# Will this change to a Trainium2 kernel pass its check?

The kernel runs 3 model parts in a row (qformer, siglip, santa) on the 8 cores of one Trainium2 chip. It is written with Tile and Bass and kept as a source tree under src/, which a build step joins into one file. The check builds it, runs it in the instruction-level simulator with the race detector on, and compares the outputs with a reference. The source before the change passes.

## The change

~~~diff
--- a/src/santa/layer.py
+++ b/src/santa/layer.py
@@ -29,25 +29,21 @@
     k.x.gather("t_mix", p.mix_all[:], p.mix_give[:])
 def out_half(k, p):
     nc, ones, ident = k.nc, k.consts.ones, k.consts.ident
-    res = p.res_got[:].rearrange("p c (b i) -> p (c b) i", i=2)
-    mix = p.mix_all[:].rearrange("p c (b h) -> p (c b) h", h=16)
-    ps = [k.arena.bank(i)[0:96, 0:128] for i in range(2)]
-    for i in range(2):
-        with Section(k, f"t_out{i}") as s:
-            if not i:
-                s.dve.meet(*p.y, 0, 1)
-                s.pe.meet(*p.w_o, 0, 1)
-                for j in range(2):
-                    nc.tensor.matmul(ps[j], lhsT=ones[0:1, 0:96], rhs=p.rows[:, 128 + 128 * j : 256 + 128 * j], start=True, stop=False)
-                    nc.tensor.matmul(ps[j], lhsT=res[:, :, j], rhs=ident[:], start=False, stop=False)
-                warm(k, 6)
-            for h in range(16):
-                ins = nc.tensor.matmul(ps[i], lhsT=mix[:, :, h], rhs=p.w_o[h // 8][:, h % 8, 128 * i : 128 * i + 128], start=False, stop=h == 15)
-            s.dve.wait(s.pe.did(ins))
-            s.dve.did(nc.vector.tensor_copy(p.y[i][:], ps[i]))
-        k.x.gather(f"t_y{i}", p.y_all[i][:], p.y[i][:])
+    with Section(k, "t_out") as s:
+        s.dve.meet(p.y, 0)
+        s.pe.meet(*p.w_o, 0)
+        ps = k.arena.bank(0)[0:96, 0:256]
+        nc.tensor.matmul(ps, lhsT=ones[0:1, 0:96], rhs=p.rows[:, 128:384], start=True, stop=False)
+        res = p.res_got[:].rearrange("p c (b i) -> p (c b) i", i=2)
+        for i in range(2):
+            nc.tensor.matmul(ps[:, 128 * i : 128 * i + 128], lhsT=res[:, :, i], rhs=ident[:], start=False, stop=False)
+        warm(k, 6)
+        mix = p.mix_all[:].rearrange("p c (b h) -> p (c b) h", h=16)
+        for h in range(16):
+            ins = nc.tensor.matmul(ps, lhsT=mix[:, :, h], rhs=p.w_o[h // 8][:, h % 8, :], start=False, stop=h == 15)
+        s.dve.wait(s.pe.did(ins))
+        s.dve.did(nc.vector.tensor_copy(p.y[:], ps))
+    k.x.gather("t_y", p.y_all[:], p.y[:])
 def store(k, p, out):
-    halves = out.rearrange("b (s i c) -> i b s c", s=8, i=2)
-    for i in range(2):
-        k.nc.sync.dma_start(out=halves[i], in_=p.y_all[i][:])
+    k.nc.sync.dma_start(out=out.rearrange("b (s c) -> b s c", s=8), in_=p.y_all[:])
 
--- a/src/santa/plan.py
+++ b/src/santa/plan.py
@@ -20,7 +20,7 @@
         self.ones80 = p("t_ones80", [128, 81], BF)
         self.diag = p("t_diag", [128, 3, 64], BF)
         self.mix_give, self.mix_all = p("t_mix_give", [128, 192], BF), p("t_mix_all", [128, 8, 192], BF)
-        self.y, self.y_all = ([p(f"t_{n}{i}", [96, *more, 128], BF) for i in range(2)] for n, more in (("y", ()), ("y_all", (8,))))
+        self.y, self.y_all = p("t_y", [96, 256], BF), p("t_y_all", [96, 8, 256], BF)
     def shared(self):
-        return [self.res_got, *self.h.all, self.q_got, self.mix_all, *self.y_all]
+        return [self.res_got, *self.h.all, self.q_got, self.mix_all, self.y_all]
 
--- a/src/schedule.py
+++ b/src/schedule.py
@@ -69,7 +69,7 @@
     p, s, t = QformerPlan(m), SiglipPlan(m), SantaPlan(m)
     with tc.manual_schedule():
         halves = [*p.x, p.y, *s.x, s.y, t.h]
-        names = ["k", "v", "mix0", "mix1", "y0", "s_mix", "y1", "t_res", "t_q", "t_mix", "t_y0", "t_y1", *[n for h in halves for n in h.names()]]
+        names = ["k", "v", "mix0", "mix1", "y0", "s_mix", "y1", "t_res", "t_q", "t_mix", "t_y", *[n for h in halves for n in h.names()]]
         k.x = Exchanges(k, names, [*p.shared(), *s.shared(), *t.shared(), k.y0_all, k.y1_all])
         setup(k, p)
         qformer_load.first(k, p, st)
@@ -102,15 +102,13 @@
         siglip.attention(k, s)
         st.after(s.mix_got)
         siglip_load.down_weights(k, s, st)
-        st.after(s.mix_got)
-        santa_load.half(k, st, "w_q", t.w_q, 0, k.nc.scalar)
+        santa_load.half(k, st, "w_q", t.w_q, 0)
         siglip.out(k, s)
         st.after(s.x[1].all[1])
         for name, tensor in (("k_past", t.k_nat), ("v_past", t.v_nat)):
             santa_load.cache(k, name, tensor, st)
         santa_load.loads(k, t, st, ("w_k", "w_v"))
-        st.after(s.x[1].all[1])
-        santa_load.half(k, st, "w_q", t.w_q, 1, k.nc.scalar)
+        santa_load.half(k, st, "w_q", t.w_q, 1)
         siglip.ffn(k, s)
         santa.turn_keys(k, t)
         st.after(s.y.got[1])
~~~

## Review

The change merges two output halves in santa/layer.py into one tile and one exchange, and moves w_q loads to another queue with fewer waits in schedule.py. How does schedule.py as it stands set up the memory regions, semaphores and exchanges?

~~~text
$ cat -n src/schedule.py | sed -n '1,80p'
1	from src.common.arena import BF, F32, Arena
2	from src.common.attend import Scratch
3	from src.common.consts import Consts
4	from src.common.exchange import Exchanges
5	from src.common.lines import Section
6	from src.common.norm import Norm
7	from src.common.rows_out import natural, store
8	from src.common.setup import more_vectors, setup
9	from src.common.stream import Stream
10	from src.common.warm import Warm
11	from src.common.vectors import Columns, Stack
12	from src.qformer import layer as qformer
13	from src.qformer import load as qformer_load
14	from src.qformer.plan import Plan as QformerPlan
15	from src.santa import layer as santa
16	from src.santa import load as santa_load
17	from src.santa import residual as santa_residual
18	from src.santa.plan import Plan as SantaPlan
19	from src.siglip import layer as siglip
20	from src.siglip import load as siglip_load
21	from src.siglip import residual as siglip_residual
22	from src.siglip.pack import pack
23	from src.siglip.plan import Plan as SiglipPlan
24	class Memory:
25	    def __init__(self, a):
26	        self.kept = a.region("kept", 25 * 1024)
27	        self.early = a.region("early", 42752)
28	        self.outs = a.region("outs", 24576)
29	        self.siglip = a.region("siglip", 29120)
30	        self.siglip_out = a.region("siglip_out", 20736)
31	        self.work = a.region("work", 62 * 1024)
32	        self.last = self.work.again(36 * 1024)
33	class State:
34	    def __init__(self, tc, ins, outs):
35	        self.tc, self.nc, self.ins, self.outs = tc, tc.nc, ins, outs
36	        self.arena = Arena(self.nc)
37	        self.memory = m = Memory(self.arena)
38	        put = m.kept.put
39	        self.sems = {n: tc.alloc_semaphore("line_" + n) for n in ("pe", "act", "dve", "pool")}
40	        self.eye_sem, self.setup_sem, self.v_row_sem = (tc.alloc_semaphore(n) for n in ("eye", "setup", "v_row"))
41	        self.vector_sems = [tc.alloc_semaphore(f"vectors{i}") for i in range(3)]
42	        self.consts, self.norm, self.attn = Consts(self, put), Norm(put), Scratch(put)
43	        self.stack, self.stack2, self.stack3, self.stack4 = (Stack(put, f"stack{i}", n) for i, n in enumerate((3, 19, 39, 100)))
44	        columns = Columns(self.stack, self.stack2, self.stack3, self.stack4)
45	        self.col, self.wide = columns.col, columns.wide
46	        self.stream, self.warm = Stream(self), Warm(put, BF)
47	        self.x_sems = [tc.alloc_semaphore(f"x{i}") for i in range(3)]
48	        self.w_sems = [tc.alloc_semaphore(f"w{i}") for i in range(4)]
49	        self.y0_all = self.nc.dram_tensor("y0_all", [256, 768], BF)
50	        self.y1_all = self.nc.dram_tensor("y1_all", [256, 1152], BF)
51	        self.w_rest = self.nc.dram_tensor("w_rest", [128, 1152], BF)
52	def between(k, p, s):
53	    with Section(k, "q_end") as sec:
54	        a = qformer.close(k, sec, p)
55	        siglip_residual.enter(k, sec, s, p.y0T, a)
56	    s.x[0].send(k)
57	    natural(k, "y0_rows", p.y0T, p.y0, 6, (3,))
58	    k.x.gather_rows("y0", k.y0_all[:, :], p.y0[:], behind=s.x[0].all[1])
59	def last(k, s, t):
60	    with Section(k, "s_end") as sec:
61	        santa_residual.enter(k, sec, t, s.y1T, siglip.close(k, sec, s))
62	    t.h.send(k)
63	    k.x.scatter("t_res", t.res_got[:], t.res_give[:].rearrange("p (s f) -> p s f", s=8))
64	    natural(k, "y1_rows", s.y1T, s.y1, 9, (4, 5))
65	    k.x.gather_rows("y1", k.y1_all[:, :], s.y1[:], behind=t.h.all[1])
66	def run(tc, ins, outs):
67	    k = State(tc, ins, outs)
68	    m, st = k.memory, k.stream
69	    p, s, t = QformerPlan(m), SiglipPlan(m), SantaPlan(m)
70	    with tc.manual_schedule():
71	        halves = [*p.x, p.y, *s.x, s.y, t.h]
72	        names = ["k", "v", "mix0", "mix1", "y0", "s_mix", "y1", "t_res", "t_q", "t_mix", "t_y0", "t_y1", *[n for h in halves for n in h.names()]]
73	        k.x = Exchanges(k, names, [*p.shared(), *s.shared(), *t.shared(), k.y0_all, k.y1_all])
74	        setup(k, p)
75	        qformer_load.first(k, p, st)
76	        qformer.self_half(k, p)
77	        st.after(p.mix_got[0])
78	        qformer_load.cross(k, p, st)
79	        qformer_load.later_vectors(k, k.stack3)
80	        more_vectors(k, "vectors3", k.nc.sync, k.vector_sems[1], k.stack3)
~~~

Lines 1 to 80 showed the memory regions, four w semaphores, three x semaphores, and the exchange names with t_y0 and t_y1 at line 72; the load and layer order after line 80 was not shown. What follows from line 81?

~~~text
$ cat -n src/schedule.py | sed -n '81,150p'
81	        qformer.first_out(k, p)
82	        extra = [*siglip_load.vectors(k, k.stack4), *santa_load.vectors(k, t, k.stack4)]
83	        more_vectors(k, "vectors4", k.nc.sync, k.vector_sems[2], k.stack4, extra)
84	        siglip_load.out_rest(k, st)
85	        qformer.cross_queries(k, p)
86	        st.after(p.v)
87	        qformer_load.late(k, p, st)
88	        qformer.cross_half(k, p)
89	        st.after(p.mix_got[1])
90	        qformer_load.ffn_weights(k, p, st)
91	        qformer.second_out(k, p)
92	        st.after(p.x[1].all[1])
93	        siglip_load.loads(k, s, st)
94	        qformer.ffn(k, p)
95	        pack(k, s)
96	        st.after(p.y.got[1])
97	        siglip_load.out_weights(k, s, st, slice(0, 4))
98	        between(k, p, s)
99	        st.after(s.x[0].all[1])
100	        siglip_load.out_weights(k, s, st, slice(4, 8))
101	        siglip_load.up_weights(k, s, st)
102	        siglip.attention(k, s)
103	        st.after(s.mix_got)
104	        siglip_load.down_weights(k, s, st)
105	        st.after(s.mix_got)
106	        santa_load.half(k, st, "w_q", t.w_q, 0, k.nc.scalar)
107	        siglip.out(k, s)
108	        st.after(s.x[1].all[1])
109	        for name, tensor in (("k_past", t.k_nat), ("v_past", t.v_nat)):
110	            santa_load.cache(k, name, tensor, st)
111	        santa_load.loads(k, t, st, ("w_k", "w_v"))
112	        st.after(s.x[1].all[1])
113	        santa_load.half(k, st, "w_q", t.w_q, 1, k.nc.scalar)
114	        siglip.ffn(k, s)
115	        santa.turn_keys(k, t)
116	        st.after(s.y.got[1])
117	        santa_load.half(k, st, "w_o", t.w_o, 0)
118	        last(k, s, t)
119	        store(k, k.outs[0], k.y0_all)
120	        santa.queries_half(k, t)
121	        st.after(t.q_got)
122	        santa_load.half(k, st, "w_o", t.w_o, 1)
123	        santa.attention_half(k, t)
124	        store(k, k.outs[1], k.y1_all)
125	        santa.out_half(k, t)
126	        santa.store(k, t, outs[2])
127	        k.x.close()
~~~

How does Stream in src/common/stream.py choose the default queue and semaphore, and how long does a wait set by after last?

~~~text
$ cat -n src/common/stream.py | sed -n '1,80p'
1	SLOTS = 8
2	RUN = 768
3	def chunks(n, run=RUN):
4	    parts = -(-n // run)
5	    cuts = [n * i // parts for i in range(parts + 1)]
6	    return [slice(a, b) for a, b in zip(cuts, cuts[1:])]
7	class Stream:
8	    def __init__(self, k):
9	        self.k, self.turn, self.gate = k, 0, None
10	        self.ring = [k.tc.alloc_semaphore(f"ring{i}") for i in range(SLOTS)]
11	    def load(self, tensor, *parts, reads=(), run=RUN, queue=None):
12	        sem, queue = self.ring[self.turn % SLOTS], queue or self.k.nc.sync
13	        self.turn += 1
14	        gate, self.gate = self.gate, None
15	        tensors = [t[:] for t in (tensor, gate, *reads) if t is not None]
16	        pieces = [(v[..., c], x[..., c]) for v, x in parts for c in chunks(v.shape[-1], run)]
17	        with self.k.tc.tile_critical(name=f"load{self.turn}", done={(sem, 16 * len(pieces)): tensors}):
18	            if gate is not None:
19	                queue.keepalive_nop([queue.lower_ap(gate[:])])
20	            for view, source in pieces:
21	                queue.dma_start(out=view, in_=source).then_inc(sem, 16)
22	    def after(self, buffer):
23	        self.gate = buffer
~~~

Stream lines 11 to 22 showed that load defaults to nc.sync, takes the ring semaphores in turn, and uses a gate for one load. The changed w_q halves therefore lose their own gate. Which region and offsets does w_q take in SantaPlan?

~~~text
$ cat -n src/santa/plan.py | sed -n '1,60p'
1	from src.common.arena import BF, F32
2	from src.common.halves import Gathered
3	CUTS = (0, 8, 16)
4	class Plan:
5	    def __init__(self, m):
6	        p = m.early.again().put
7	        self.w_k, self.w_v = p("t_w_k", [128, 16, 128], BF), p("t_w_v", [128, 16, 128], BF)
8	        self.w_q, self.w_o = ([p(f"t_{n}{i}", [128, 8, 256], BF) for i in range(2)] for n in ("w_q", "w_o"))
9	        p = m.kept.put
10	        self.rows = p("t_rows", [1, 128 + 256], BF)
11	        p = m.outs.again().put
12	        self.k_nat, self.v_nat = p("t_k_nat", [80, 12, 4, 128], BF), p("t_v_nat", [81, 12, 4, 128], BF)
13	        p = m.last.put
14	        self.kT = p("t_kT", [128, 12, 321], BF)
15	        self.res_give, self.res_got = p("t_res_give", [128, 16 * 12], BF), p("t_res_got", [128, 8, 24], BF)
16	        self.h = Gathered(p, "t_h", CUTS, 12)
17	        self.q_give, self.q_got = p("t_q_give", [128, 8, 24], BF), p("t_q_got", [128, 16, 24], BF)
18	        self.v_new = p("t_v_new", [12, 128], BF)
19	        self.pT = p("t_pT", [81, 4, 192], BF)
20	        self.ones80 = p("t_ones80", [128, 81], BF)
21	        self.diag = p("t_diag", [128, 3, 64], BF)
22	        self.mix_give, self.mix_all = p("t_mix_give", [128, 192], BF), p("t_mix_all", [128, 8, 192], BF)
23	        self.y, self.y_all = ([p(f"t_{n}{i}", [96, *more, 128], BF) for i in range(2)] for n, more in (("y", ()), ("y_all", (8,))))
24	    def shared(self):
25	        return [self.res_got, *self.h.all, self.q_got, self.mix_all, *self.y_all]
~~~

SantaPlan put w_q at line 8 in the early region, again. Hazards to settle: stale early bytes under w_q, sync queue order, PSUM bank sharing and matmul width. How does Arena track overlapping tensors, offsets and banks?

~~~text
$ cat -n src/common/arena.py | sed -n '1,80p'
1	from concourse import mybir
2	BF = mybir.dt.bfloat16
3	F32 = mybir.dt.float32
4	SIZE = {BF: 2, F32: 4}
5	SLAB = 206 * 1024
6	class Arena:
7	    def __init__(self, nc):
8	        self.nc = nc
9	        self.base = (nc.sbuf_base + 31) // 32 * 32
10	        self.slab = nc.alloc_sbuf_tensor("slab", [128, SLAB], mybir.dt.uint8)
11	        self.top = 0
12	        self.psum = [nc.alloc_psum_tensor(f"bank{i}", [128, 512], F32) for i in range(8)]
13	        self.tensors = {t.name: t for t in self.psum}
14	    def at(self, name, shape, dtype, offset):
15	        n = SIZE[dtype]
16	        for s in shape[1:]:
17	            n *= s
18	        end = offset + (n + 31) // 32 * 32
19	        assert end <= SLAB, f"{name} ends at {end}, past the slab"
20	        t = self.nc.alloc_sbuf_tensor_at(name, list(shape), dtype, offset=self.base + offset)
21	        self.tensors[t.name] = t
22	        return t, end
23	    def region(self, name, size):
24	        r = Region(self, name, self.top, size)
25	        self.top += size
26	        assert self.top <= SLAB, f"{name} ends at {self.top}"
27	        return r
28	    def bank(self, i, dtype=F32):
29	        ap = self.psum[i][:]
30	        return ap if dtype == F32 else ap.bitcast(dtype)
31	class Region:
32	    def __init__(self, arena, name, start, size):
33	        self.arena, self.name, self.start, self.size, self.top = arena, name, start, size, start
34	    def put(self, name, shape, dtype):
35	        t, self.top = self.arena.at(name, shape, dtype, self.top)
36	        assert self.top <= self.start + self.size, f"{name} ends at {self.top - self.start} of {self.size} in {self.name}"
37	        return t
38	    def again(self, offset=0):
39	        return Region(self.arena, self.name, self.start + offset, self.size - offset)
~~~

Arena lines 12 to 39 showed plain offset placement, 32-byte rounding, an assert on region size, and eight banks of 512 F32; nothing in those lines records who owned bytes before. The changed out_half calls s.dve.meet(p.y, 0) and s.pe.meet(*p.w_o, 0). What do meet, wait and did in src/common/lines.py do with these arguments?

~~~text
$ cat -n src/common/lines.py | sed -n '1,80p'
1	import re
2	class Line:
3	    def __init__(self, engine, sem, psum):
4	        self.engine, self.sem, self.psum, self.n = engine, sem, psum, 0
5	    def did(self, ins):
6	        ins.then_inc(self.sem, 1)
7	        self.n += 1
8	        return self, self.n
9	    def wait(self, *marks):
10	        for line, n in marks:
11	            self.engine.wait_ge(line.sem, n)
12	    def meet(self, *tensors):
13	        tensors = [self.psum[t] if isinstance(t, int) else t for t in tensors]
14	        self.engine.clobber_nop([self.engine.lower_ap(t[:]) for t in tensors])
15	    def settle(self):
16	        if self.n:
17	            self.engine.wait_ge(self.sem, self.n)
18	class Section:
19	    def __init__(self, k, name):
20	        self.k, self.name, self.done, self.handed = k, name, {}, set()
21	        nc, psum = k.nc, k.arena.psum
22	        engines = {"pe": nc.tensor, "act": nc.scalar, "dve": nc.vector, "pool": nc.gpsimd}
23	        self.pe, self.act, self.dve, self.pool = (Line(e, k.sems[n], psum) for n, e in engines.items())
24	        self.lines = self.pe, self.act, self.dve, self.pool
25	    def hand(self, tensor, *marks):
26	        tensor = self.k.arena.psum[tensor] if isinstance(tensor, int) else tensor
27	        for line, n in marks:
28	            self.done.setdefault((line.sem, n), []).append(tensor[:])
29	        self.handed.add(tensor.name)
30	    def counted(self, sem, total, *tensors):
31	        self.done[(sem, total)] = [t[:] for t in tensors]
32	        self.handed.update(t.name for t in tensors)
33	    def __enter__(self):
34	        self.guard = self.k.tc.tile_critical(name=self.name, done=self.done)
35	        self.guard.__enter__()
36	        return self
37	    def __exit__(self, kind, value, trace):
38	        if kind is None:
39	            tensors = self.k.arena.tensors
40	            for line in self.lines:
41	                if not line.n:
42	                    continue
43	                body = " ".join(str(i) for i in self.k.nc.cur_bb.bb.instructions if str(i.engine) == str(line.engine.engine))
44	                named = dict.fromkeys(re.findall(r"sym_ap\(([^)]*)\)", body))
45	                rest = [tensors[n][:] for n in named if n in tensors and n not in self.handed]
46	                self.done.setdefault((line.sem, line.n), []).extend(rest)
47	        return self.guard.__exit__(kind, value, trace)
~~~

Lines 12 to 14, in class Line, and lines 39 to 46, in class Section, showed that meet is a clobber on the named tensors and the exit marks the arena tensors that each counting engine named, unless they were handed, as done at its count. The w_q halves load into the early region with no gate in the changed schedule. Which qformer tensors share bytes 8192 to 16384 of early with w_q?

~~~text
$ cat -n src/qformer/plan.py | sed -n '1,60p'
1	from src.common.arena import BF, F32
2	from src.common.attend import Rings
3	from src.common.halves import Gathered, Scattered
4	SELF = Rings(rows=(0, 1), shifted=(2, 3), sums=(5,), outputs=(4,))
5	CROSS = Rings(rows=(0, 1), shifted=(2, 3), sums=(5,), outputs=(4, 6))
6	MEMORY = (6, 5)
7	CUTS = (0, 3, 6)
8	class Plan:
9	    def __init__(self, m):
10	        p = m.early.put
11	        self.x_nat = [p("x_nat0", [96, 768], BF), p("x_nat1", [80, 768], BF), p("x_nat2", [80, 768], BF)]
12	        self.x_own = p("x_own", [32, 768], BF)
13	        self.mem_nat = p("mem_nat", [128, 1408], BF)
14	        self.w_ck, self.w_cv = ([p(f"{n}{half}", [128, 11, 384], BF) for half in (0, 1)] for n in ("w_ck", "w_cv"))
15	        p = m.outs.put
16	        self.w_o, self.w_co = (p(n, [128, 8, 768], BF) for n in ("w_o", "w_co"))
17	        p = m.kept.put
18	        self.y0T = p("y0T", [128, 6, 32], BF)
19	        self.y0 = p("y0", [32, 768], BF)
20	        p = m.work.put
21	        self.w_q, self.w_k, self.w_v, self.w_cq = (p(n, [128, 6, 128], BF) for n in ("w_q", "w_k", "w_v", "w_cq"))
22	        self.w_up = p("w_up", [128, 6, 384], BF)
23	        self.w_down = p("w_down", [128, 3, 768], BF)
24	        self.xT = p("xT", [128, 6, 256], BF)
25	        self.memT = p("memT", [128, 11, 128], BF)
26	        self.row_v, self.rows = p("q_row_v", [1, 128], BF), p("q_rows", [1, 768 * 2], BF)
27	        self.masked_bias = p("masked_bias", [128, 2], F32)
28	        self.qz = p("qz", [128, 3, 128], BF)
29	        self.kT = p("kT", [128, 8, 128], BF)
30	        self.v = p("v", [128, 8, 128], BF)
31	        self.kT_self = p("kT_self", [128, 256], BF)
32	        self.v_self = p("v_self", [128, 2, 128], BF)
33	        self.k_give, self.v_give = p("k_give", [128, 8, 128], BF), p("v_give", [128, 8, 128], BF)
34	        self.mix_give = p("mix_give", [128, 8, 32], BF)
35	        self.mix_got = [p(f"mix_got{n}", [128, 8, 32], BF) for n in (0, 1)]
36	        self.xb = p("xb", [128, 6, 32], F32)
37	        self.r = p("r", [128, 6, 32], F32)
38	        x0 = Gathered(p, "x0", CUTS, 32)
39	        self.x = [x0, Gathered(p, "x1", CUTS, 32, x0.give)]
40	        self.hid = p("hid", [128, 3, 256], BF)
41	        self.y = Scattered(p, "y", (0, 4, 6))
42	    def shared(self):
43	        return [self.kT, self.v, *self.mix_got, *self.x[0].all, *self.x[1].all, *self.y.got]
~~~

By the plan lines, w_q0 and w_q1 span early bytes 8192 to 16384, over mem_nat (6144 to 8960) and w_ck0 (8960 to 17408) of the qformer. Stream.load calls tile_critical with a done map and only a gate nop when set. Which pages describe tile_critical and its automatic waits?

~~~text
$ grep -rnE 'tile_critical|clobber_nop|keepalive_nop' docs
(library or docs, not printed)
~~~

The grep pointed to docs/trainium-docs/programming-models/02-tile.md lines 118 to 180 on critical sections. What waits and orders does Tile add with a done map?

~~~text
$ cat -n docs/trainium-docs/programming-models/02-tile.md | sed -n '116,186p'
(library or docs, not printed)
~~~

The page showed that with a done map Tile delays an instruction of the body until prior uses of its tensors are over, that at a body's edges it orders aliases (shared bytes placed by alloc_sbuf_tensor_at under different names) as it orders overlapping accesses, and that an increment of a listed semaphore, unless it comes from another core, is held until the count of the section before is complete, so the gate is not the w_q guard. Which code in src reads or hands mem_nat and w_ck, the earlier owners of w_q bytes, and which uses counted or hand?

~~~text
$ grep -rnE 'w_ck|mem_nat|\.hand\(|\.counted\(' src
src/common/setup.py:11:            s.counted(sem, 16, t)
src/common/setup.py:14:        s.hand(c.ones, a)
src/common/setup.py:15:        s.hand(k.warm.source, b)
src/common/setup.py:22:            s.counted(sem, 16, t)
src/common/setup.py:26:        s.counted(k.setup_sem, 16 * len(k.stack.parts), k.stack.raw)
src/common/setup.py:31:        s.counted(k.vector_sems[0], 16 * len(k.stack2.parts), k.stack2.raw)
src/common/setup.py:41:        s.counted(sem, 16 * len(parts), stack.raw, *[t for t, *_ in extra])
src/common/ffn.py:16:    s.hand(hid, marks[-1])
src/common/ffn.py:36:    s.hand(y.give[i], *marks)
src/qformer/self_attention.py:34:    s.hand(p.mix_give, a)
src/qformer/layer.py:41:        s.hand(p.v_give, (s.act, s.act.n))
src/qformer/inputs.py:12:    s.hand(p.xT, a)
src/qformer/plan.py:13:        self.mem_nat = p("mem_nat", [128, 1408], BF)
src/qformer/plan.py:14:        self.w_ck, self.w_cv = ([p(f"{n}{half}", [128, 11, 384], BF) for half in (0, 1)] for n in ("w_ck", "w_cv"))
src/qformer/memory.py:9:        ps, ins = turn_blocks(k, [p.mem_nat[:, 128 * j : 128 * j + 128] for j in range(lo, hi)], bank, 128)
src/qformer/memory.py:17:        w, col = p.w_ck[at // 384], at % 384
src/qformer/memory.py:25:    s.hand(MEMORY[b], a)
src/qformer/load.py:33:    st.load(p.mem_nat, (p.mem_nat[:], k.ins["qformer_mem"][:, :]))
src/qformer/load.py:35:    half(k, st, "w_ck", p.w_ck, 0)
src/qformer/load.py:38:    half(k, st, "w_ck", p.w_ck, 1)
src/qformer/cross_attention.py:14:    s.hand(p.mix_give, a)
src/qformer/residual.py:14:        s.hand(give, dve.did(nc.vector.tensor_tensor(give[:], part, wide(bias, 32, lo, hi), ALU.add)))
src/santa/layer.py:14:        s.counted(dma, 16 * 12, p.v_nat, p.v_new)
src/santa/projections.py:33:    s.hand(p.q_give, *marks)
src/santa/attention.py:53:    s.hand(p.mix_give, a)
src/santa/residual.py:11:        s.hand(give, s.dve.did(nc.vector.tensor_tensor(give[:], part, wide("t_b_a", 12, lo, hi), ALU.add)))
src/santa/residual.py:19:    s.hand(p.res_give, a)
src/siglip/layer.py:36:            s.hand(bank, marks[bank])
src/siglip/attention.py:54:    s.hand(p.mix_give, a)
src/siglip/attention.py:55:    s.hand(p.ext_give, a)
src/siglip/residual.py:10:        s.hand(give, s.dve.did(k.nc.vector.tensor_tensor(give[:], part, k.wide(bias, 32, lo, hi), ALU.add)))
~~~

That list showed mem_nat and w_ck read in src/qformer/memory.py at lines 9 and 17, and not handed under those names. The moved loads write their bytes from the sync queue instead of the scalar one. Which engines read those two tensors, and which section counts end the reads?

~~~text
$ cat -n src/qformer/memory.py | sed -n '1,40p'
1	from src.common.matmul import chain
2	from src.common.turn import turn_blocks
3	from src.common.warm import BANK
4	from src.qformer.plan import MEMORY
5	def starts(c):
6	    return c // 2 * 192 + c % 2 * 64
7	def turn(k, s, p):
8	    for bank, (lo, hi) in ((MEMORY[0], (0, 8)), (BANK, (8, 11))):
9	        ps, ins = turn_blocks(k, [p.mem_nat[:, 128 * j : 128 * j + 128] for j in range(lo, hi)], bank, 128)
10	        a = s.pe.did(ins)
11	        s.dve.wait(a)
12	        s.dve.did(k.nc.vector.tensor_copy(p.memT[:, lo:hi, :], ps))
13	def keys(k, s, p, b, tiles):
14	    nc, ps = k.nc, k.arena.bank(MEMORY[b])
15	    for t in tiles:
16	        at, here = starts(4 * b + t), ps[:, 128 * t : 128 * t + 128]
17	        w, col = p.w_ck[at // 384], at % 384
18	        chain(nc, here, [(w[:, j, col : col + 128], p.memT[:, j, :]) for j in range(11)], stop=False)
19	        ins = nc.tensor.matmul(here, lhsT=p.rows[:, at : 128 + at], rhs=k.consts.ones[0:1, :], start=False, stop=True)
20	    return s.pe.did(ins)
21	def keys_out(k, s, p, b, ready):
22	    s.act.wait(ready)
23	    ps = k.arena.bank(MEMORY[b])
24	    a = s.act.did(k.nc.scalar.copy(p.k_give[:, 4 * b : 4 * b + 4, :], ps.rearrange("p (s r) -> p s r", r=128)))
25	    s.hand(MEMORY[b], a)
26	def values(k, s, p, b):
27	    nc = k.nc
28	    ps = k.arena.bank(MEMORY[b])[:, 0:384]
29	    chain(nc, ps, [(p.memT[:, j, :], p.w_cv[b][:, j, :]) for j in range(11)], stop=False)
30	    a = s.pe.did(nc.tensor.matmul(ps, lhsT=k.consts.ones[0:1, :], rhs=p.rows[:, 768 + 384 * b : 1152 + 384 * b], start=False, stop=True))
31	    give = p.v_give[:].rearrange("p (j e) c -> p j e c", e=2)
32	    s.act.wait(a)
33	    for e in range(2):
34	        s.act.did(nc.scalar.copy(give[:, 2 * b : 2 * b + 2, e, :], ps.rearrange("p (j c) -> p j c", c=192)[:, :, 64 * e : 64 * e + 128]))
~~~

src/qformer/memory.py lines 9 to 30 put mem_nat and w_ck reads in turn_blocks and matmuls whose section counts are PE marks, so the w_q side is settled. The PSUM side of out_half now writes bank 0 over 256 columns after attention. Which reader and marks does src/santa/attention.py leave on bank 0?

~~~text
$ cat -n src/santa/attention.py | sed -n '1,70p'
1	from concourse import mybir
2	from src.common.matmul import chain
3	from src.santa.config import SCALE
4	from src.santa.keys import TILES
5	ALU = mybir.AluOpType
6	ACT = mybir.ActivationFunctionType
7	def run(k, s, p):
8	    nc, ones, ident = k.nc, k.consts.ones, k.consts.ident
9	    pe, act, dve = s.pe, s.act, s.dve
10	    maxes, recip = k.attn.maxes, k.attn.recip[:, 0:192]
11	    q = lambda b, n: p.q_got[:].rearrange("p r (h b) -> p (r h) b", b=12)[:, 0:n, b]
12	    turned = []
13	    for u in range(3):
14	        ps = k.arena.bank(u)[:, 0:321]
15	        for i in range(4):
16	            b = 4 * u + i
17	            ins = nc.tensor.matmul(ps[32 * i : 32 * i + 32, :], lhsT=q(b, 32), rhs=p.kT[:, b, :], start=True, stop=True)
18	        a = pe.did(ins)
19	        dve.wait(a)
20	        top = maxes[:, u : u + 1]
21	        a = dve.did(nc.vector.tensor_reduce(top, ps, mybir.AxisListType.X, ALU.max))
22	        dve.wait(a)
23	        heads = ident[:].rearrange("p (b h) -> p b h", h=32)[:, :, 0:16]
24	        out = p.diag[:, u, :].rearrange("p (b h) -> p b h", h=16)
25	        turned.append(dve.did(nc.vector.tensor_scalar(out, heads, top, -1.0, ALU.mult, ALU.mult)))
26	    pairs = [k.arena.bank(3 + i)[0 : 80 + i, 0:384].rearrange("p (i c) -> p i c", i=2) for i in range(2)]
27	    for u in range(3):
28	        pe.wait(turned[u])
29	        for i, at, rows in TILES:
30	            ps, one = pairs[i // 2][:, i % 2, :], p.ones80 if i == 2 else ones
31	            width = 80 + i // 2
32	            nc.tensor.matmul(ps[:, 64 * u : 64 * u + 64], lhsT=one[:, 0:width], rhs=p.diag[:, u, :], start=u == 0 and i % 2 == 0, stop=False)
33	            for b in range(4 * u, 4 * u + 4):
34	                last = b == 11 and i % 2
35	                ins = nc.tensor.matmul(ps[0:rows, 16 * b : 16 * b + 16], lhsT=p.kT[:, b, at : at + rows], rhs=q(b, 16), start=False, stop=bool(last))
36	            if u == 2 and i % 2:
37	                a = pe.did(ins)
38	                act.wait(a)
39	                a = act.did(nc.scalar.activation(p.pT[0:width, i - 1 : i + 1, :], pairs[i // 2], ACT.Exp, scale=SCALE))
40	    pe.wait(a)
41	    total, o = k.arena.bank(5)[:, 0:192], k.arena.bank(6)[:, 0:192]
42	    a = pe.did(chain(nc, total, [(ones[0:rows, :], p.pT[0:rows, i, :]) for i, _, rows in TILES]))
43	    act.wait(a)
44	    a = act.did(nc.scalar.activation(recip, total, ACT.Ln))
45	    act.wait(a)
46	    r = act.did(nc.scalar.activation(recip, recip, ACT.Exp, scale=-1.0))
47	    for b in range(12):
48	        here = slice(16 * b, 16 * b + 16)
49	        ins = chain(nc, o[:, here], [(p.v_nat[0:rows, b, i, :], p.pT[0:rows, i, here]) for i, _, rows in TILES])
50	    a = pe.did(ins)
51	    dve.wait(a, r)
52	    a = dve.did(nc.vector.tensor_tensor(p.mix_give[:], o, recip, ALU.mult))
53	    s.hand(p.mix_give, a)
~~~

attention.py lines 13 to 25 left bank 0 read by DVE under counted marks. Limits on the broadcast were not seen and stay open with small weight. Does the changed kernel pass?

## Verdict

1. The change merges two t_y sends and y tiles into one, uses bank 0 over 256 columns, and moves both w_q loads from the scalar queue to sync without their own gates.
2. w_q bytes: w_q covers early bytes 8192 to 16384, over mem_nat (6144 to 8960) and w_ck0 (8960 to 17408). The gate did not decide this: by the Tile page, tensors placed by alloc_sbuf_tensor_at on shared bytes under different names are aliases, and their accesses are ordered at the edges of a body with a done map. memory.py reads them by PE, and Section exit lists tensors at its PE count.
3. Sync order: down_weights and the k_past cache load take the same gates ahead of the w_q halves, and load defaults to nc.sync. The ring turn order is unchanged, and an increment of a listed ring semaphore by this core is held until the count of the section before on it is complete. No cycle was found.
4. w_q use: load lists each half at its ring value.
5. PSUM: 256 F32 fit the 512 of bank 0. Attention's bank 0 read is under DVE counts, and out_half meets bank 0 on PE and DVE.
6. Store: column s*256 + i*128 + c is kept.
7. Weighing most: an unseen limit on the 512-byte row broadcast, open; siglip's y1 rows of 2304 bytes make failure unlikely. It likely passes.

Forecast: passes.

## The check

~~~text
tile_stack_qformer_siglip_santa.py: 43 modules, 1445 lines
Relative error of output 0 in the simulator: 3.465e-03
Relative error of output 1 in the simulator: 4.517e-03
Relative error of output 2 in the simulator: 5.242e-03
1 passed
~~~

## What the pass rests on

The answer was passes, and the run gave 1 passed with output 2 at 5.242e-03. The merged out_half keeps one DVE wait on one PE count for all 256 columns of bank 0. Does the check fail, and with which error, when that wait goes while the PE increment stays?

In the changed out_half, s.dve.wait(s.pe.did(ins)) is the wait between the last of the 16 mix matmuls on PE and the DVE copy of bank 0 into p.y. The Tile page says Tile adds no waits between instructions of one body, and the meets of both engines come ahead of these matmuls. Without it nothing printed holds the copy behind them, so DVE can copy bank 0 while PE still accumulates there, and the race detector should report the copy against the matmuls.

~~~diff
--- a/src/santa/layer.py
+++ b/src/santa/layer.py
@@ -41,7 +41,7 @@
         mix = p.mix_all[:].rearrange("p c (b h) -> p (c b) h", h=16)
         for h in range(16):
             ins = nc.tensor.matmul(ps, lhsT=mix[:, :, h], rhs=p.w_o[h // 8][:, h % 8, :], start=False, stop=h == 15)
-        s.dve.wait(s.pe.did(ins))
+        s.pe.did(ins)
         s.dve.did(nc.vector.tensor_copy(p.y[:], ps))
     k.x.gather("t_y", p.y_all[:], p.y[:])
 def store(k, p, out):
~~~

The build likely succeeds and the simulator run likely stops with a RaceCondition between the DVE tensor_copy that reads bank 0 and a PE matmul that writes bank 0 in section t_out.

~~~text
tile_stack_qformer_siglip_santa.py: 43 modules, 1445 lines
E   concourse.bass_interp.WorkerRaceCondition: Worker process crashed during simulation: 1 (exit code 1), 2 (exit code 1), 3 (exit code 1), 4 (exit code 1), 5 (exit code 1), 6 (exit code 1), 7 (exit code 1), 8 (exit code 1)
E   Worker 1 raised bass_rust.PsumBankConflict: PSUM bank conflict (core 0): PE WRITE(bank0) and the earlier DVE READ(bank0) both use PSUM bank 0, partitions 0-31, and nothing orders them: the earlier instruction is DVE instruction #136 and engine PE is only synchronized with DVE instructions through #135. Two engines may not access one 2048-byte PSUM bank within the same 32-partition quadrant at the same time, reads included and whether or not their bytes overlap (here partitions 0-95 on DVE and 0-95 on PE): the bank is one single-ported RAM per partition and the hardware does not arbitrate. On trn2 the NEFF runs to completion and NRT reports TRAINIUM_NC_ERROR_TYPE_PSUM_COLLISION (NRT_EXEC_COMPLETED_WITH_ERR, code 1004), a colliding read can return corrupted data and a colliding Activation or DVE write is mostly dropped; measured for every pairing of a PE write, an Activation read or write and a DVE read or write in one block, clean across quadrants and across banks. Order the two with a semaphore wait, or put them on different banks. (neuron-cc's scheduler fences such pairs, in a p
E   Prior Instruction I-2497 : DVE TensorCopy wait:S[DMAHOSTGEN1_88]>=112 out=[dt.bfloat16@timed_kernel/t_y_215_set:[[256, 96], [1, 256]]] in=[dt.float32@bank0_set:[[512, 96], [1, 256]]]  update:S[line_dve]++1 layer=timed_kernel
E   Current Instruction I-2472 :  PE Matmult wait:S[line_pe]>=123 out=[dt.float32@bank0_set:[[512, 96], [1, 256]]] in=[dt.bfloat16@timed_kernel/t_rows_197_set+128:[[384, 1], [1, 256]], dt.bfloat16@timed_kernel/ones_96_set:[[128, 1], [1, 96]]] start_tensor_calc=True stop_tensor_calc=False tile_size=(32, 128) tile_position=(0, 0)  layer=timed_kernel
E   Prior READ AP: PhysicalAccessPattern(ap=[[512, 96], [1, 256]], offset=0, dtype=dt.float32, dynamic_ap_info=None, memref='bank0', memsetref='bank0_set', shape_register=None, bass_ap=None)
E   Current WRITE AP: PhysicalAccessPattern(ap=[[512, 96], [1, 256]], offset=0, dtype=dt.float32, dynamic_ap_info=None, memref='bank0', memsetref='bank0_set', shape_register=None, bass_ap=None)
E   Prior Instruction Traceback:
E     File "test_sim_stack_qformer_siglip_santa.py", line 1161, in test_tile_stack_qformer_siglip_santa
E       _rtest()
E     File "test_sim_stack_qformer_siglip_santa.py", line 867, in test_tile_stack_qformer_siglip_santa
E       _ret = tile_stack_qformer_siglip_santa_kernel(tc, ins, outs)
E     File "src/main.py:13, in tile_stack_qformer_siglip_santa_kernel
E       schedule__run(tc, ins, outs)
E     File "src/schedule.py:123, in schedule__run
E       santa_layer__out_half(k, t)
E     File "src/santa/layer.py:45, in santa_layer__out_half
E       s.dve.did(nc.vector.tensor_copy(p.y[:], ps))
E   Current Instruction Traceback:
E     File "test_sim_stack_qformer_siglip_santa.py", line 1161, in test_tile_stack_qformer_siglip_santa
E       _rtest()
E     File "test_sim_stack_qformer_siglip_santa.py", line 867, in test_tile_stack_qformer_siglip_santa
E       _ret = tile_stack_qformer_siglip_santa_kernel(tc, ins, outs)
E     File "src/main.py:13, in tile_stack_qformer_siglip_santa_kernel
E       schedule__run(tc, ins, outs)
E     File "src/schedule.py:123, in schedule__run
E       santa_layer__out_half(k, t)
E     File "src/santa/layer.py:36, in santa_layer__out_half
E       nc.tensor.matmul(ps, lhsT=ones[0:1, 0:96], rhs=p.rows[:, 128:384], start=True, stop=False)
E   (The other workers' errors are in this exception's `raised`, and on stderr.)
1 failed
~~~

## Why

In the changed src/santa/layer.py, out_half accumulates all 256 columns in bank 0, and DVE waits on line_pe for the last mix matmul before it copies the bank into t_y. That version passed, with output 2 at 5.242e-03. With only this wait removed, the run failed: worker 1 raised PsumBankConflict on bank 0, between the DVE copy at line 45 as the earlier instruction and the opening matmul on PE at line 36, with nothing ordering them. The runs do not isolate the moved w_q loads on the sync queue or the merged t_y exchange.

In these runs, out_half held where each DVE copy of a bank waited for the PE count of the last mix matmul into that bank, and failed where that wait was gone.

Read before the verdict: src/schedule.py:1-80, src/schedule.py:81-150, src/common/stream.py:1-80, src/santa/plan.py:1-60, src/common/arena.py:1-80, src/common/lines.py:1-80, src/qformer/plan.py:1-60, docs/trainium-docs/programming-models/02-tile.md:116-186, src/qformer/memory.py:1-40, src/santa/attention.py:1-70.
